# Will this change to a Trainium2 kernel pass its check?

The kernel runs 3 model parts in a row (beit, dsv2, gptneo) on the 8 cores of one Trainium2 chip. It is written with Tile and Bass and kept as a source tree under src/, which a build step joins into one file. The check builds it, runs it in the instruction-level simulator with the race detector on, and compares the outputs with a reference. The source before the change passes.

## The change

~~~diff
--- a/src/beit/finish.py
+++ b/src/beit/finish.py
@@ -8,7 +8,7 @@
 def parts(t):
     return t.y0p0, t.y0p1, t.y0p2, t.y0p3
 def piece(nc, arena, c, t, s, p):
-    ls, g = first_column("beit_ls_m"), first_column("dsv2_g_a")
+    ls = first_column("beit_ls_m")
     y, part, ks = arena.bank(SUM[p], 128), (t.yall0, t.yall1, t.yall2, t.yall3)[p], slice(2 * p, 2 * p + 2)
     own = parts(t)[p]
     accumulate(nc, y, ((c.eye[:], part[:, r, :, :]) for r in range(8))).then_inc(s.pe, 1)
@@ -17,14 +17,10 @@
         last = nc.vector.scalar_tensor_tensor(own[:, k % 2, :], y[:, (k % 2) * 64:(k % 2 + 1) * 64], c.cols_a[:, ls + k:ls + k + 1],
                                               t.x1bT[:, k, :], ALU.mult, ALU.add)
     last.then_inc(s.dve, 1)
-    nc.vector.wait_ge(s.dve, 3 * p + 1)
+    nc.vector.wait_ge(s.dve, 2 * p + 1)
     nc.vector.tensor_tensor(t.sq[:, ks, :], own[:], own[:], ALU.mult).then_inc(s.dve, 1)
-    for half in range(2):
-        gains = c.cols_b[:, g + 8 * half + 2 * p:g + 8 * half + 2 * p + 2].unsqueeze(2).broadcast_to([128, 2, 64])
-        nc.vector.tensor_tensor(t.y0g[:, half, ks, :], own[:], gains, ALU.mult)
-    nc.vector.tensor_copy(t.y0T[:, :, ks, :], own[:].unsqueeze(1).broadcast_to([128, 2, 2, 64])).then_inc(s.dve, 1)
 def squares(nc, arena, c, t, s, p):
-    nc.tensor.wait_ge(s.dve, 3 * p + 2)
+    nc.tensor.wait_ge(s.dve, 2 * p + 2)
     for k in (2 * p, 2 * p + 1):
         row = nc.tensor.matmul(arena.bank(6, 64), c.ones[:], t.sq[:, k, :], start=k == 0, stop=k == 7)
         col = nc.tensor.matmul(arena.bank(7, 1, rows=64), t.sq[:, k, :], c.ones[:, 0:1], start=k == 0, stop=k == 7)
@@ -33,18 +29,16 @@
     for p in range(4):
         piece(nc, arena, c, t, s, p)
         if p:
+            latents.project(nc, arena, parts(t)[p - 1], d, s, p - 1)
             squares(nc, arena, c, t, s, p - 1)
-        if p in (1, 2):
-            latents.project(nc, arena, t, d, s, p - 1)
+    for last in latents.project(nc, arena, parts(t)[3], d, s, 3):
+        last.then_inc(s.pe, 1)
     squares(nc, arena, c, t, s, 3).then_inc(s.pe, 1)
-    latents.project(nc, arena, t, d, s, 2)
-    for last in latents.project(nc, arena, t, d, s, 3):
-        last.then_inc(s.pe, 1)
-    nc.scalar.wait_ge(s.pe, 5)
+    nc.scalar.wait_ge(s.pe, 7)
     inv_root(nc, s, 0, t.rinv[:], arena.bank(6, 64), c.eps6[:], 1.0 / 1024)
     r = d.small[0:64, 0:1]
     inv_root(nc, s, 2, r, arena.bank(7, 1, rows=64), c.eps6[0:64, :], 1.0 / 1024)
-    return 7, 4, 12, 0
+    return 7, 4, 8, 0
 def rows(nc, arena, c, t, pieces, s):
     for i, bank in enumerate(ROWS):
         tp = arena.bank16(bank)
--- a/src/beit/plan.py
+++ b/src/beit/plan.py
@@ -37,7 +37,6 @@
     "beit.ysrc2": ("down", 12288, [128, 8, 2, 64], BF16),
     "beit.ysrc3": ("down", 14336, [128, 8, 2, 64], BF16),
     "beit.hid": ("down", 24576, [128, 4, 512], BF16),
-    "beit.y0T": ("act", 11264, [128, 2, 8, 64], BF16),
     "beit.y0p0": ("act", 8192, [128, 2, 64], BF16),
     "beit.y0p1": ("act", 8448, [128, 2, 64], BF16),
     "beit.y0p2": ("act", 8704, [128, 2, 64], BF16),
@@ -47,7 +46,6 @@
     "beit.yrow2": ("raw", 27648, [128, 1024], BF16),
     "beit.yrow3": ("const", 7296, [128, 1024], BF16),
     "beit.sq": ("act", 6656, [128, 8, 64], BF16),
-    "beit.y0g": ("act", 4096, [128, 2, 8, 64], BF16),
     "beit.rinv": ("act", 7680, [128, 64], F32),
     "beit.stats": ("act", 13312, [128, 4, 2, 6], F32),
     "beit.aggr": ("act", 13504, [128, 4, 2], F32),
--- a/src/beit/stages.py
+++ b/src/beit/stages.py
@@ -16,11 +16,14 @@
         at = k.load(done, "beit.x0", "beit.lsr")
         pid = nc.sync.partition_id()
         at = stream.rows(nc, k.s, done, (*loads.own_rows(t, k.ins, pid), *dsv2_loads.own_rows(d, k.ins, pid)), [t.xown, d.kcs], at)
-        k.load(done, "dsv2.wqr", "dsv2.wg0", at)
+        at = k.load(done, "dsv2.wqr", "dsv2.wqr", at)
+        at = stream.rows(nc, k.s, done, dsv2_loads.own_tiles(d, k.ins, pid), [d.gown, d.wkvo], at)
+        k.load(done, "beit.wo", "dsv2.lift", at)
     consts.build(nc, k.c)
-    with k.tc.tile_critical(name="pid", done={(k.s.pool, 1): []}):
-        k.pid = nc.gpsimd.partition_id()
+    with k.tc.tile_critical(name="pid", done={(k.s.pool, 1): [], (k.s.dve, 1): []}):
+        k.pid, k.on_dve = nc.gpsimd.partition_id(), nc.vector.partition_id()
         nc.gpsimd.nop().then_inc(k.s.pool, 1)
+        nc.vector.nop().then_inc(k.s.dve, 1)
 def vectors(k):
     arena, c, s, t, done = k.arena, k.c, k.s, k.b, {}
     with k.tc.tile_critical(name="beit_vec", done=done):
@@ -41,15 +44,16 @@
                              t.gb, c.eye, c.flip, c.ones, c.first, c.rows_a, c.rows_b, c.eps6, *arena.banks])
 def feed_forward(k):
     nc, tc, arena, c, s, t = k.nc, k.tc, k.arena, k.c, k.s, k.b
-    land = [t.mixr, t.hall0, t.hall1, t.yall0, t.yall1, t.yall2, t.yall3, *dsv2.landing(k), k.d.rall]
-    with tc.collective(replica_groups=EVERY, shared_outs=[x[:] for x in land], sems=12) as cc:
+    land = [t.mixr, t.hall0, t.hall1, t.yall0, t.yall1, t.yall2, t.yall3, k.d.hT, k.d.rall, k.d.wkv]
+    with tc.collective(replica_groups=EVERY, shared_outs=[x[:] for x in land], sems=13) as cc:
         scatter(cc, 0, t.mixr[:], t.mixT[:], "R p (S c) -> S p R c")
-        dsv2.fold_query(k)
+        dsv2.fold(k)
+        gather(cc, 12, k.d.wkv[:], k.d.wkvs[:])
         vectors(k)
         done = {}
         with tc.tile_critical(name="beit_out", done=done):
             nc.sync.wait_ge(s.pe, 1)
-            k.load(done, "dsv2.wkvr2", "dsv2.lift")
+            k.load(done, "beit.wdn", "dsv2.wg0")
             warm(nc, arena, c, 4, 8)
             at = out_proj.project(nc, arena, c, t, s)
             warm(nc, arena, c, 4, 8)
@@ -65,7 +69,7 @@
         done = {}
         with tc.tile_critical(name="beit_mlp", done=done):
             nc.sync.wait_ge(s.pe, 1)
-            k.load(done, "beit.wdn", "dsv2.wo")
+            k.load(done, "dsv2.wo", "dsv2.wg2")
             warm(nc, arena, c, 6, 12)
             at = mlp.up(nc, arena, c, t, s)
             done[(s.pe, at[0])] = [t.wup[:], t.hall0[:], t.hall1[:]]
@@ -85,15 +89,15 @@
     with tc.tile_critical(name="beit_end", done=done):
         nc.scalar.preload_act_table_set("natural_log_exp_and_others")
         at = finish.run(nc, arena, c, t, k.d, s)
-        done.update({(s.dve, 3 * p + 1): [y[:]] for p, y in enumerate(finish.parts(t))})
+        done.update({(s.dve, 2 * p + 1): [y[:]] for p, y in enumerate(finish.parts(t))})
         done[(s.act, 2)] = [t.rinv[:]]
-        settle(done, s, at, [t.yall0, t.yall1, t.yall2, t.yall3, t.y0g, t.y0T, t.x1bT, t.sq, k.d.wkvr, k.d.small,
-                             c.eye, c.ones, c.cols_a, c.cols_b, c.eps6, *arena.banks])
+        settle(done, s, at, [t.yall0, t.yall1, t.yall2, t.yall3, t.x1bT, t.sq, k.d.wkv, k.d.small,
+                             c.eye, c.ones, c.cols_a, c.eps6, *arena.banks])
 def rows(k):
     arena, t, s, done, pieces = k.arena, k.b, k.s, {}, dsv2.landing(k)
     with k.tc.tile_critical(name="beit_rows", done=done):
         at = finish.rows(k.nc, arena, k.c, t, pieces, s)
-        settle(done, s, at, [*pieces, *finish.row_tiles(t), k.c.eye, *[arena.banks[i] for i in finish.ROWS]])
+        settle(done, s, at, [k.d.hT, *finish.row_tiles(t), k.c.eye, *[arena.banks[i] for i in finish.ROWS]])
 def output(k):
     for i, rows in enumerate(finish.row_tiles(k.b)):
         k.out(k.outs[0][i * 128:(i + 1) * 128, :], rows[:])
--- a/src/common/order.py
+++ b/src/common/order.py
@@ -1,11 +1,10 @@
 ORDER = (
     "beit.x0", "beit.x1", "beit.x2", "beit.x3", "beit.wq", "beit.wk", "beit.wv", "beit.hank0", "beit.hank1", "beit.bor", "beit.lsr",
     "dsv2.wqr", "beit.wo", "beit.wup",
-    "dsv2.cos", "dsv2.sin", "dsv2.grow",
-    "dsv2.wkvr0", "dsv2.wkvr1", "dsv2.wg0",
-    "dsv2.wkvr2", "dsv2.wkvr3", "dsv2.lift",
-    "beit.wdn", "dsv2.wo",
-    "gptneo.k0", "gptneo.k1", "dsv2.wu0",
+    "dsv2.cos", "dsv2.sin", "dsv2.grow", "dsv2.lift",
+    "beit.wdn", "dsv2.wg0",
+    "dsv2.wo", "dsv2.wg2",
+    "gptneo.k0", "gptneo.k1", "dsv2.wu0", "dsv2.wu2",
     "dsv2.wg1", "dsv2.wu1", "dsv2.sg1", "dsv2.su1", "dsv2.wd0", "dsv2.wd1", "dsv2.wd2", "dsv2.wd3",
     "gptneo.wq", "gptneo.wk", "gptneo.wv", "gptneo.v0", "gptneo.v1", "gptneo.wo",
 )
--- a/src/dsv2/attention.py
+++ b/src/dsv2/attention.py
@@ -1,11 +1,14 @@
+import concourse.bass as bass
 from concourse import mybir
 from src.common.consts import first_column
 from src.common.softmax import attend
 ALU = mybir.AluOpType
-def scale_residual(nc, c, t, s):
+def residual(nc, c, t, s, pid):
     g = first_column("dsv2_g_m")
+    nc.vector.tensor_copy(t.resid[:].unsqueeze(1), t.hT[:, bass.ds(pid % 4, 1), 2:8, :, :]).then_inc(s.dve, 1)
+    nc.vector.wait_ge(s.dve, 1)
     for m in range(2):
-        nc.vector.tensor_scalar(t.residg[:, m, :].rearrange("p (r c) -> p r c", r=6), t.resid[:, 2:8, m, :],
+        nc.vector.tensor_scalar(t.residg[:, m, :].rearrange("p (r c) -> p r c", r=6), t.resid[:, :, m, :],
                                 c.cols_b[:, g + m:g + m + 1], None, ALU.mult)
 def run(nc, arena, c, t, s, at):
     def scores(tiles):
--- a/src/dsv2/config.py
+++ b/src/dsv2/config.py
@@ -1,5 +1,5 @@
 SCALE = 0.093819419
 HID_TILES = [128] * 6 + [112]
-SPLIT = 384
+SPLIT = 256, 384
 HALVES = slice(0, 192), slice(192, 384)
 
--- a/src/dsv2/experts.py
+++ b/src/dsv2/experts.py
@@ -7,7 +7,7 @@
 ACT = mybir.ActivationFunctionType
 def half(nc, arena, t, s, w, name, bank, j, m, tokens=slice(0, 384)):
     n = HID_TILES[j]
-    for part in {0: (f"w{name}0",), 3: (f"w{name}1",), 5: (f"s{name}1",)}.get(j, ()) if m == 0 else ():
+    for part in {0: (f"w{name}0",), 2: (f"w{name}2",), 3: (f"w{name}1",), 5: (f"s{name}1",)}.get(j, ()) if m == 0 else ():
         load = NUMBER["dsv2." + part]
         nc.tensor.wait_ge(s.ring[load % RING], 16 * (load // RING + 1))
     for r in range(8):
--- a/src/dsv2/latents.py
+++ b/src/dsv2/latents.py
@@ -1,21 +1,14 @@
 from concourse import mybir
 from src.common.consts import first_column
 from src.common.norms import inv_root
-from src.common.order import NUMBER
-from src.common.sems import RING
 ALU = mybir.AluOpType
 ACT = mybir.ActivationFunctionType
-def project(nc, arena, b, t, s, p):
-    for part in (p // 2 * 2, p // 2 * 2 + 1) if p % 2 == 0 else ():
-        load = NUMBER[f"dsv2.wkvr{part}"]
-        nc.tensor.wait_ge(s.ring[load % RING], 16 * (load // RING + 1))
-    nc.tensor.wait_ge(s.dve, 3 * p + 3)
+def project(nc, arena, y0, t, s, p):
+    nc.tensor.wait_ge(s.dve, 2 * p + 1)
     last = []
     for out, cols in ((arena.bank(0, rows=64), slice(0, 512)), (arena.bank(3, 64, rows=64), slice(512, 576))):
         for k in (2 * p, 2 * p + 1):
-            for half in range(2):
-                mm = nc.tensor.matmul(out, b.y0g[:, half, k, :], t.wkvr[:, 8 * half + k, cols],
-                                      start=k == 0 and half == 0, stop=k == 7 and half == 1)
+            mm = nc.tensor.matmul(out, y0[:, k % 2, :], t.wkv[:, k, cols], start=k == 0, stop=k == 7)
         last.append(mm)
     return last
 def norm(nc, arena, c, t, s):
--- a/src/dsv2/lift.py
+++ b/src/dsv2/lift.py
@@ -1,9 +1,9 @@
 from src.common.order import NUMBER
 from src.common.pe import accumulate, empty
 from src.common.sems import RING
-from src.dsv2.attention import scale_residual
-def run(nc, arena, c, t, s):
-    scale_residual(nc, c, t, s)
+from src.dsv2.attention import residual
+def run(nc, arena, c, t, s, pid):
+    residual(nc, c, t, s, pid)
     nc.vector.tensor_copy(t.latv[:].rearrange("p k (r c) -> p k r c", r=6),
                           t.lat[:, 2:8, 0:4, :].rearrange("p r k c -> p k r c")).then_inc(s.dve, 1)
     load = NUMBER["dsv2.lift"]
@@ -13,7 +13,7 @@
         accumulate(nc, out, ((t.lift[:, k, h * 256:h * 256 + 128], t.lat[:, 2:8, k, :]) for k in range(4))).then_inc(s.pe, 1)
         nc.scalar.wait_ge(s.pe, h + 1)
         empty(nc, s, True, t.kn[:, h, :], out)
-    nc.tensor.wait_ge(s.dve, 1)
+    nc.tensor.wait_ge(s.dve, 2)
     for j in range(3):
         out = arena.bank((5, 6, 3)[j], 256)
         if j == 2:
@@ -22,5 +22,5 @@
         accumulate(nc, out, ((t.latv[:, k, j * 128:(j + 1) * 128], v[:, k, :, :]) for k in range(4))).then_inc(s.pe, 1)
         nc.vector.wait_ge(s.pe, 3 + j)
         empty(nc, s, False, t.v[:, j, :], out)
-    return 5, 2, 4, 0
+    return 5, 2, 5, 0
 
--- a/src/dsv2/loads.py
+++ b/src/dsv2/loads.py
@@ -6,13 +6,10 @@
     out = {"dsv2.wqr": (t.wqr[:], tiles(ins["dsv2_w_q"][:, :]), t.wqr),
            "dsv2.lift": (t.lift[:], tiles(ins["dsv2_w_lift"][:, :]), t.lift),
            "dsv2.wo": (t.wo[:], tiles(ins["dsv2_w_o"][:, :]), t.wo)}
-    for n, first in enumerate((0, 8, 4, 12)):
-        k = slice(first, first + 4)
-        out[f"dsv2.wkvr{n}"] = (t.wkvr[:, k, :], tiles(ins["dsv2_w_kv"][:, :])[:, k, :], t.wkvr)
     for w, name, a, b in ((t.wg, "g", "dsv2_w_gate", "dsv2_w_sg"), (t.wu, "u", "dsv2_w_up", "dsv2_w_su")):
         expert = tiles(ins[a][0, :, :])
-        out[f"dsv2.w{name}0"] = (w[:, :, 0:SPLIT], expert[:, :, 0:SPLIT], w)
-        out[f"dsv2.w{name}1"] = (w[:, :, SPLIT:704], expert[:, :, SPLIT:704], w)
+        for part, cols in (("0", slice(0, SPLIT[0])), ("2", slice(*SPLIT)), ("1", slice(SPLIT[1], 704))):
+            out[f"dsv2.w{name}{part}"] = (w[:, :, cols], expert[:, :, cols], w)
         out[f"dsv2.s{name}1"] = (w[:, :, 704:880], tiles(ins[b][:, :]), w)
     down, shared = ins["dsv2_w_down"], ins["dsv2_w_sd"]
     out["dsv2.wd0"] = (t.wd[:, 0:5, :], tiles(down[0, 0:640, :]), t.wd)
@@ -27,4 +24,9 @@
     own = bass.ds((pid * 64 + 256) % 384, 64)
     for q, name in ((0, "cos"), (3, "sin")):
         yield t.kcs[:, q * 32:(q + 1) * 32], ins["dsv2_" + name][own, :]
+def own_tiles(t, ins, pid):
+    for n in range(2):
+        rows = bass.ds(pid * 128 + 1024 * n, 128)
+        yield t.gown[:, n:n + 1], ins["dsv2_g_a"][rows].unsqueeze(1)
+        yield t.wkvo[:, n, :], ins["dsv2_w_kv"][rows, :]
 
--- a/src/dsv2/out_proj.py
+++ b/src/dsv2/out_proj.py
@@ -26,7 +26,7 @@
         for tokens in parts:
             cores = slice(tokens.start // 64, tokens.stop // 64)
             last = nc.vector.tensor_tensor(t.x2T[:, m, tokens].rearrange("p (r c) -> p r c", c=64),
-                                           where(m, tokens).rearrange("p (r c) -> p r c", c=64), t.resid[:, 2:8, m, :][:, cores, :], ALU.add)
+                                           where(m, tokens).rearrange("p (r c) -> p r c", c=64), t.resid[:, cores, m, :], ALU.add)
         last.then_inc(s.dve, 1)
         nc.vector.wait_ge(s.dve, dve + 1)
         nc.vector.tensor_tensor(t.sq[:, m, :], t.x2T[:, m, :], t.x2T[:, m, :], ALU.mult).then_inc(s.dve, 1)
--- a/src/dsv2/plan.py
+++ b/src/dsv2/plan.py
@@ -1,7 +1,9 @@
 from src.common.arena import BF16, F32
 TABLE = {
     "dsv2.wqr": ("raw", 0, [128, 16, 384], BF16),
-    "dsv2.wkvr": ("raw", 12288, [128, 16, 576], BF16),
+    "dsv2.wkv": ("raw", 12288, [128, 8, 576], BF16),
+    "dsv2.wkvo": ("raw", 21504, [128, 2, 576], BF16),
+    "dsv2.wkvs": ("raw", 23808, [128, 576], BF16),
     "dsv2.wqc": ("attn", 0, [128, 8, 512], BF16),
     "dsv2.lift": ("attn", 17408, [128, 4, 512], BF16),
     "dsv2.wo": ("attn", 21504, [128, 16, 256], BF16),
@@ -9,6 +11,9 @@
     "dsv2.wu": ("up", 0, [128, 16, 880], BF16),
     "dsv2.wd": ("down", 0, [128, 7, 2048], BF16),
     "dsv2.diag": ("act", 2048, [128, 16, 128], BF16),
+    "dsv2.down": ("act", 6144, [128, 2, 128], BF16),
+    "dsv2.gown": ("const", 9984, [128, 2], BF16),
+    "dsv2.gownf": ("const", 10016, [128, 2], F32),
     "dsv2.qtab": ("const", 3200, [128, 384], F32),
     "dsv2.cs": ("const", 4736, [128, 3, 128], BF16),
     "dsv2.kcs": ("const", 5504, [64, 128], BF16),
@@ -20,16 +25,13 @@
     "dsv2.krot": ("const", 8960, [64, 2, 64], BF16),
     "dsv2.ktmp": ("const", 9216, [64, 2, 64], F32),
     "dsv2.small": ("const", 9728, [128, 64], F32),
-    "dsv2.hT0": ("attn", 8192, [128, 8, 2, 64], BF16),
-    "dsv2.hT1": ("attn", 10240, [128, 8, 2, 64], BF16),
-    "dsv2.hT2": ("attn", 12288, [128, 8, 2, 64], BF16),
-    "dsv2.hT3": ("attn", 14336, [128, 8, 2, 64], BF16),
+    "dsv2.hT": ("attn", 8192, [128, 4, 8, 2, 64], BF16),
     "dsv2.rall": ("act", 0, [1, 8, 64], F32),
     "dsv2.rq": ("act", 2048, [128, 384], F32),
     "dsv2.lat": ("early", 8192, [128, 8, 5, 64], BF16),
     "dsv2.mix0": ("early", 13312, [128, 8, 384], BF16),
     "dsv2.mix1": ("early", 19456, [128, 8, 384], BF16),
-    "dsv2.resid": ("early", 25600, [128, 8, 2, 64], BF16),
+    "dsv2.resid": ("early", 25600, [128, 6, 2, 64], BF16),
     "dsv2.qn": ("early", 27648, [128, 2, 384], BF16),
     "dsv2.qr": ("early", 29184, [128, 2, 384], BF16),
     "dsv2.kn": ("early", 30720, [128, 2, 384], BF16),
--- a/src/dsv2/query.py
+++ b/src/dsv2/query.py
@@ -3,7 +3,7 @@
 ALU = mybir.AluOpType
 BANKS = (4, 1, 2, 7)
 def piece(nc, arena, t, p, outputs=range(4)):
-    h = (t.hT0, t.hT1, t.hT2, t.hT3)[p]
+    h = t.hT[:, p, :, :, :]
     for n in outputs:
         for k in range(2):
             mm = nc.tensor.matmul(arena.bank(BANKS[n], 384), t.wqc[:, 2 * p + k, n * 128:(n + 1) * 128], h[:, 2:8, k, :],
--- a/src/dsv2/stages.py
+++ b/src/dsv2/stages.py
@@ -7,14 +7,11 @@
 from src.common.warm import warm
 from src.dsv2 import attention as mix
 from src.dsv2.config import HALVES
-from src.dsv2.start import landing
 from src.dsv2 import down as out_sums, experts as hidden, finish as total, latents, lift, out_proj, query
 from src.gptneo import stages as gptneo
 def attention(k):
-    nc, tc, arena, c, s, t, b = k.nc, k.tc, k.arena, k.c, k.s, k.d, k.b
-    hT = landing(k)
-    with tc.collective(replica_groups=EVERY, shared_outs=[x[:] for x in (t.resid, t.lat, t.mix0, t.mix1)], sems=4) as cc:
-        scatter(cc, 2, beit.flat(t.resid), b.y0T[:].rearrange("p d (s k) c -> p (d s) (k c)", k=2))
+    nc, tc, arena, c, s, t = k.nc, k.tc, k.arena, k.c, k.s, k.d
+    with tc.collective(replica_groups=EVERY, shared_outs=[x[:] for x in (t.lat, t.mix0, t.mix1)], sems=3) as cc:
         done = {}
         with tc.tile_critical(name="dsv2_entry", done=done):
             nc.sync.wait_ge(s.pe, 3)
@@ -28,16 +25,16 @@
             at = query.roots(nc, arena, c, t, s, at)
             done[(s.dve, at[2])] = [arena.banks[3][:]]
             at = query.last_piece(nc, arena, t, s, at)
-            settle(done, s, at, [t.wqc, t.latn, t.ktmp, t.krot, t.kcs, t.small, *hT, t.rall, t.rq, t.qn, t.qr, t.qtab,
+            settle(done, s, at, [t.wqc, t.latn, t.ktmp, t.krot, t.kcs, t.small, t.hT, t.rall, t.rq, t.qn, t.qr, t.qtab,
                                  c.eye, c.ones32, c.cols_b, c.eps6, *[arena.banks[i] for i in (1, 2, 4, 7)]])
-        gather(cc, 3, beit.flat(t.lat), t.lsrc[:].rearrange("p k c -> p (k c)"))
+        gather(cc, 2, beit.flat(t.lat), t.lsrc[:].rearrange("p k c -> p (k c)"))
         beit.rows(k)
         done = {}
         with tc.tile_critical(name="dsv2_mix", done=done):
-            at = lift.run(nc, arena, c, t, s)
+            at = lift.run(nc, arena, c, t, s, k.on_dve)
             at, first = mix.run(nc, arena, c, t, s, at)
             done[(s.act, first)] = [t.mixs0[:]]
-            settle(done, s, at, [t.lat, t.latv, t.lift, t.kn, t.v, t.qn, t.qr, t.p, t.pt, t.small, t.mixs1, t.resid, t.residg,
+            settle(done, s, at, [t.lat, t.latv, t.lift, t.kn, t.v, t.qn, t.qr, t.p, t.pt, t.small, t.mixs1, t.hT, t.resid, t.residg,
                                  c.eye, c.mask, c.cols_b, *arena.banks])
         for h, (dst, src) in enumerate(((t.mix0, t.mixs0), (t.mix1, t.mixs1))):
             gather(cc, h, dst[:], src[:])
--- a/src/dsv2/start.py
+++ b/src/dsv2/start.py
@@ -1,7 +1,11 @@
 from src.common.sems import settle
 from src.dsv2 import config, weights
-def fold_query(k):
+def fold(k):
     s, t, done = k.s, k.d, {}
+    with k.tc.tile_critical(name="dsv2_fold", done=done):
+        at = weights.fold_own(k.nc, k.arena, k.c, t, s, (0, 0, 0, 0))
+        settle(done, s, at, [t.gown, t.gownf, t.down, t.wkvo, t.wkvs, k.c.eye, k.arena.banks[3], k.arena.banks[7]])
+    done = {}
     with k.tc.tile_critical(name="dsv2_fold_q", done=done):
         at = weights.fold_query(k.nc, k.arena, k.c, t, s)
         settle(done, s, at, [t.diag, t.wqr, t.wqc, k.c.eye, k.c.cols_b, *[k.arena.banks[i] for i in (0, 1, 2, 6)]])
@@ -11,5 +15,5 @@
         at = weights.tables(k.nc, k.arena, k.c, t, s, config.SCALE)
         settle(done, s, at, [t.cs, t.cst, t.kcs, t.grow, t.gates, t.qtab, k.c.eye, k.c.ones, k.arena.banks[1], k.arena.banks[7]])
 def landing(k):
-    return k.d.hT0, k.d.hT1, k.d.hT2, k.d.hT3
+    return [k.d.hT[:, p, :, :, :] for p in range(4)]
 
--- a/src/dsv2/weights.py
+++ b/src/dsv2/weights.py
@@ -1,7 +1,7 @@
 from concourse import mybir
 from src.common.consts import first_column
 from src.common.order import NUMBER
-from src.common.pe import empty, turn
+from src.common.pe import accumulate, empty, turn
 from src.common.sems import RING
 ALU = mybir.AluOpType
 def diagonals(nc, c, t, s):
@@ -30,6 +30,24 @@
     nc.vector.tensor_copy(w[:, :, :, 192:224], w[:, :, :, 160:192])
     nc.vector.tensor_copy(w[:, :, :, 224:256], w[:, :, :, 128:160]).then_inc(s.dve, 1)
     return 8, 4, 13, 0
+def fold_own(nc, arena, c, t, s, at):
+    pe, act, dve, pool = at
+    nc.vector.wait_ge(s.rows, 128)
+    nc.vector.tensor_copy(t.gownf[:], t.gown[:]).then_inc(s.dve, 1)
+    nc.vector.wait_ge(s.dve, dve + 1)
+    for n in range(2):
+        last = nc.vector.tensor_scalar(t.down[:, n, :], c.eye[:], t.gownf[:, n:n + 1], None, ALU.mult)
+    last.then_inc(s.dve, 1)
+    nc.tensor.wait_ge(s.rows, 128)
+    nc.tensor.wait_ge(s.dve, dve + 2)
+    for bank, cols in ((7, slice(0, 512)), (3, slice(512, 576))):
+        out = arena.bank(bank, cols.stop - cols.start)
+        accumulate(nc, out, ((t.down[:, n, :], t.wkvo[:, n, cols]) for n in range(2))).then_inc(s.pe, 1)
+    nc.scalar.wait_ge(s.pe, pe + 1)
+    empty(nc, s, True, t.wkvs[:, 0:512], arena.bank(7))
+    nc.vector.wait_ge(s.pe, pe + 2)
+    empty(nc, s, False, t.wkvs[:, 512:576], arena.bank(3, 64))
+    return pe + 2, act + 1, dve + 3, pool
 def tables(nc, arena, c, t, s, scale):
     for name, engine in (("grow", nc.tensor), ("cos", nc.vector), ("sin", nc.vector)):
         load = NUMBER["dsv2." + name]
~~~

## Review

The diff changes the load ranges in src/beit/stages.py, adds a second stream.rows call for own_tiles, and reorders ORDER in src/common/order.py. This look asks which lines define load, rows, ring and RING, and where s.rows is waited on.

~~~text
$ grep -rnE 's\.rows|\.load\(|def load|def rows|RING|stream\.|k\.pid|on_dve|landing|shared_outs' src
src/gptneo/attention.py:3:from src.common.sems import RING
src/gptneo/attention.py:29:        nc.tensor.wait_ge(s.ring[load % RING], 16 * (load // RING + 1))
src/gptneo/weights.py:3:from src.common.sems import RING
src/gptneo/weights.py:7:    nc.tensor.wait_ge(s.ring[load % RING], 16 * (load // RING + 1))
src/gptneo/out_proj.py:5:from src.common.sems import RING
src/gptneo/out_proj.py:12:    nc.tensor.wait_ge(s.ring[load % RING], 16 * (load // RING + 1))
src/gptneo/loads.py:3:def loads(t, ins):
src/gptneo/qkv.py:4:from src.common.sems import RING
src/gptneo/qkv.py:10:    nc.tensor.wait_ge(s.ring[load % RING], 16 * (load // RING + 1))
src/schedule.py:23:    def load(self, done, first, last, at=0):
src/schedule.py:24:        return stream.issue(self.nc, self.s, self.loads, done, first, last, at)
src/common/stream.py:2:from src.common.sems import RING
src/common/stream.py:7:        if n >= RING:
src/common/stream.py:8:            nc.sync.wait_ge(s.ring[n % RING], 16 * (n // RING))
src/common/stream.py:9:        nc.sync.dma_start(dst, src).then_inc(s.ring[n % RING], 16)
src/common/stream.py:13:def rows(nc, s, done, pairs, tensors, at):
src/common/stream.py:15:        nc.sync.dma_start(dst, src).then_inc(s.rows, 16)
src/common/consts.py:48:def load_columns(nc, c, s, ins):
src/common/consts.py:54:def load_first(nc, c, s, ins):
src/common/sems.py:1:RING = 24
src/common/sems.py:8:        self.ring = [tc.alloc_semaphore(f"ring{i}") for i in range(RING)]
src/beit/stages.py:16:        at = k.load(done, "beit.x0", "beit.lsr")
src/beit/stages.py:18:        at = stream.rows(nc, k.s, done, (*loads.own_rows(t, k.ins, pid), *dsv2_loads.own_rows(d, k.ins, pid)), [t.xown, d.kcs], at)
src/beit/stages.py:19:        k.load(done, "dsv2.wqr", "dsv2.wg0", at)
src/beit/stages.py:22:        k.pid = nc.gpsimd.partition_id()
src/beit/stages.py:44:    land = [t.mixr, t.hall0, t.hall1, t.yall0, t.yall1, t.yall2, t.yall3, *dsv2.landing(k), k.d.rall]
src/beit/stages.py:45:    with tc.collective(replica_groups=EVERY, shared_outs=[x[:] for x in land], sems=12) as cc:
src/beit/stages.py:52:            k.load(done, "dsv2.wkvr2", "dsv2.lift")
src/beit/stages.py:68:            k.load(done, "beit.wdn", "dsv2.wo")
src/beit/stages.py:79:        for p, (dst, src) in enumerate(zip(dsv2.landing(k), finish.parts(t))):
src/beit/stages.py:92:def rows(k):
src/beit/stages.py:93:    arena, t, s, done, pieces = k.arena, k.b, k.s, {}, dsv2.landing(k)
src/beit/norm_in.py:4:from src.common.sems import RING
src/beit/norm_in.py:12:    nc.vector.wait_ge(s.ring[load % RING], 16 * (load // RING + 1))
src/beit/mlp.py:5:from src.common.sems import RING
src/beit/mlp.py:11:    nc.tensor.wait_ge(s.ring[load % RING], 16 * (load // RING + 1))
src/beit/mlp.py:28:    nc.tensor.wait_ge(s.ring[load % RING], 16 * (load // RING + 1))
src/beit/finish.py:48:def rows(nc, arena, c, t, pieces, s):
src/beit/attention.py:5:from src.common.sems import RING
src/beit/attention.py:13:        nc.tensor.wait_ge(s.ring[n % RING], 16 * (n // RING + 1))
(74 lines in all)
~~~

The loader is in src/common/stream.py, with RING = 24 from src/common/sems.py and a wait on an earlier turn of the same ring semaphore; lines with s.rows waits lay beyond the forty printed. This look reads that file: what do load and rows register as done, and does a later load range depend on an earlier one?

~~~text
$ cat -n src/common/stream.py | sed -n '1,25p'
1	from src.common.order import NUMBER, ORDER
2	from src.common.sems import RING
3	def issue(nc, s, loads, done, first, last, at=0):
4	    numbers = range(NUMBER[first], NUMBER[last] + 1)
5	    for i, n in enumerate(numbers):
6	        dst, src, tensor = loads[ORDER[n]]
7	        if n >= RING:
8	            nc.sync.wait_ge(s.ring[n % RING], 16 * (n // RING))
9	        nc.sync.dma_start(dst, src).then_inc(s.ring[n % RING], 16)
10	        nc.sync.nop().then_inc(s.sp, 1)
11	        done[(s.sp, at + i + 1)] = [tensor[:]]
12	    return at + len(numbers)
13	def rows(nc, s, done, pairs, tensors, at):
14	    for dst, src in pairs:
15	        nc.sync.dma_start(dst, src).then_inc(s.rows, 16)
16	    nc.sync.nop().then_inc(s.sp, 1)
17	    done[(s.sp, at + 1)] = [x[:] for x in tensors]
18	    return at + 1
~~~

The first grep pointed to src/beit/stages.py lines 16 to 92 for all load ranges of the BEiT part. This look reads the file's stages: what stands before every load?

~~~text
$ cat -n src/beit/stages.py | sed -n '1,80p'
1	from src.beit import attention as mix
2	from src.beit import finish, loads, mlp, norm_in, out_proj, qkv
3	from src.common import consts, stream
4	from src.common.exchange import EVERY, gather, scatter
5	from src.common.sems import settle
6	from src.common.warm import warm
7	from src.dsv2 import loads as dsv2_loads
8	from src.dsv2 import start as dsv2
9	def flat(x):
10	    return x[:].rearrange("p r k c -> p r (k c)")
11	def start(k):
12	    nc, t, d = k.nc, k.b, k.d
13	    nc.scalar.preload_act_table_set("natural_log_exp_and_others")
14	    done = {}
15	    with k.tc.tile_critical(name="loads_in", done=done):
16	        at = k.load(done, "beit.x0", "beit.lsr")
17	        pid = nc.sync.partition_id()
18	        at = stream.rows(nc, k.s, done, (*loads.own_rows(t, k.ins, pid), *dsv2_loads.own_rows(d, k.ins, pid)), [t.xown, d.kcs], at)
19	        k.load(done, "dsv2.wqr", "dsv2.wg0", at)
20	    consts.build(nc, k.c)
21	    with k.tc.tile_critical(name="pid", done={(k.s.pool, 1): []}):
22	        k.pid = nc.gpsimd.partition_id()
23	        nc.gpsimd.nop().then_inc(k.s.pool, 1)
24	def vectors(k):
25	    arena, c, s, t, done = k.arena, k.c, k.s, k.b, {}
26	    with k.tc.tile_critical(name="beit_vec", done=done):
27	        at = out_proj.vectors(k.nc, arena, c, t, s)
28	        settle(done, s, at, [t.lsa, t.lsr, t.bls, c.cols_a, c.ones, arena.banks[3]])
29	def attention(k):
30	    nc, tc, arena, c, s, t = k.nc, k.tc, k.arena, k.c, k.s, k.b
31	    done = {}
32	    with tc.tile_critical(name="beit_in", done=done):
33	        warm(nc, arena, c, 5, 12)
34	        consts.load_first(nc, c, s, k.ins)
35	        consts.load_columns(nc, c, s, k.ins)
36	        at = norm_in.run(nc, arena, c, t, s)
37	        done.update({(s.dve, at[2] + 1): [c.cols_a[:]], (s.dve, at[2] + 3): [c.cols_b[:]]})
38	        at = qkv.run(nc, arena, c, t, s, at)
39	        at = mix.run(nc, arena, c, t, s, at)
40	        settle(done, s, at, [t.x, t.h, t.hT, t.stats, t.aggr, t.small, t.wq, t.wk, t.wv, t.qT, t.kT, t.v, t.p, t.pt, t.mixT, t.hank,
41	                             t.gb, c.eye, c.flip, c.ones, c.first, c.rows_a, c.rows_b, c.eps6, *arena.banks])
42	def feed_forward(k):
43	    nc, tc, arena, c, s, t = k.nc, k.tc, k.arena, k.c, k.s, k.b
44	    land = [t.mixr, t.hall0, t.hall1, t.yall0, t.yall1, t.yall2, t.yall3, *dsv2.landing(k), k.d.rall]
45	    with tc.collective(replica_groups=EVERY, shared_outs=[x[:] for x in land], sems=12) as cc:
46	        scatter(cc, 0, t.mixr[:], t.mixT[:], "R p (S c) -> S p R c")
47	        dsv2.fold_query(k)
48	        vectors(k)
49	        done = {}
50	        with tc.tile_critical(name="beit_out", done=done):
51	            nc.sync.wait_ge(s.pe, 1)
52	            k.load(done, "dsv2.wkvr2", "dsv2.lift")
53	            warm(nc, arena, c, 4, 8)
54	            at = out_proj.project(nc, arena, c, t, s)
55	            warm(nc, arena, c, 4, 8)
56	            at = out_proj.norm(nc, arena, c, t, s, at)
57	            done[(s.act, at[1])] = [t.hs0[:]]
58	            done[(s.dve, at[2])] = [t.hs1[:]]
59	            at = out_proj.turn_residual(nc, arena, c, t, s, at)
60	            settle(done, s, at, [t.mixr, t.wo, t.lsa, t.xown, t.bor, t.x1, t.stats, t.aggr, t.small, t.hn, t.x1bT, t.bls, c.eye, c.eye32, c.halves, c.ones,
61	                                 c.cols_a, c.eps6, *[arena.banks[i] for i in (0, 2, 3, 4, 5, 7)]])
62	        for p in range(2):
63	            gather(cc, 1 + p, flat((t.hall0, t.hall1)[p]), (t.hs0, t.hs1)[p][:].rearrange("p k c -> p (k c)"))
64	        dsv2.tables(k)
65	        done = {}
66	        with tc.tile_critical(name="beit_mlp", done=done):
67	            nc.sync.wait_ge(s.pe, 1)
68	            k.load(done, "beit.wdn", "dsv2.wo")
69	            warm(nc, arena, c, 6, 12)
70	            at = mlp.up(nc, arena, c, t, s)
71	            done[(s.pe, at[0])] = [t.wup[:], t.hall0[:], t.hall1[:]]
72	            at = mlp.down(nc, arena, t, s, at)
73	            for p, y in enumerate((t.ysrc0, t.ysrc1, t.ysrc2, t.ysrc3)):
74	                done.setdefault((s.act, at[1] - 6 + 2 * p), []).append(y[:])
75	            settle(done, s, at, [t.wdn, t.hid, c.cols_a, c.ones, c.eye, *arena.banks])
76	        for p in range(4):
77	            scatter(cc, 3 + p, flat((t.yall0, t.yall1, t.yall2, t.yall3)[p]), flat((t.ysrc0, t.ysrc1, t.ysrc2, t.ysrc3)[p]))
78	        last_sums(k)
79	        for p, (dst, src) in enumerate(zip(dsv2.landing(k), finish.parts(t))):
80	            gather(cc, 7 + p, flat(dst), src[:].rearrange("p k c -> p (k c)"))
~~~

The diff adds, removes or reshapes tiles in src/beit/plan.py and src/dsv2/plan.py, in regions raw, act, const, attn and early. This look reads the first 60 lines of the DSV2 table: which tiles lie at the bytes now taken by dsv2.wkvo, dsv2.wkvs, dsv2.down, dsv2.gown and dsv2.hT?

~~~text
$ cat -n src/dsv2/plan.py | sed -n '1,60p'
1	from src.common.arena import BF16, F32
2	TABLE = {
3	    "dsv2.wqr": ("raw", 0, [128, 16, 384], BF16),
4	    "dsv2.wkvr": ("raw", 12288, [128, 16, 576], BF16),
5	    "dsv2.wqc": ("attn", 0, [128, 8, 512], BF16),
6	    "dsv2.lift": ("attn", 17408, [128, 4, 512], BF16),
7	    "dsv2.wo": ("attn", 21504, [128, 16, 256], BF16),
8	    "dsv2.wg": ("gate", 0, [128, 16, 880], BF16),
9	    "dsv2.wu": ("up", 0, [128, 16, 880], BF16),
10	    "dsv2.wd": ("down", 0, [128, 7, 2048], BF16),
11	    "dsv2.diag": ("act", 2048, [128, 16, 128], BF16),
12	    "dsv2.qtab": ("const", 3200, [128, 384], F32),
13	    "dsv2.cs": ("const", 4736, [128, 3, 128], BF16),
14	    "dsv2.kcs": ("const", 5504, [64, 128], BF16),
15	    "dsv2.cst": ("const", 7936, [128, 2, 96], BF16),
16	    "dsv2.grow": ("const", 8960, [1, 384], BF16),
17	    "dsv2.gates": ("const", 5760, [128, 2, 384], BF16),
18	    "dsv2.lsrc": ("const", 7296, [128, 5, 64], BF16),
19	    "dsv2.latn": ("const", 7936, [64, 512], BF16),
20	    "dsv2.krot": ("const", 8960, [64, 2, 64], BF16),
21	    "dsv2.ktmp": ("const", 9216, [64, 2, 64], F32),
22	    "dsv2.small": ("const", 9728, [128, 64], F32),
23	    "dsv2.hT0": ("attn", 8192, [128, 8, 2, 64], BF16),
24	    "dsv2.hT1": ("attn", 10240, [128, 8, 2, 64], BF16),
25	    "dsv2.hT2": ("attn", 12288, [128, 8, 2, 64], BF16),
26	    "dsv2.hT3": ("attn", 14336, [128, 8, 2, 64], BF16),
27	    "dsv2.rall": ("act", 0, [1, 8, 64], F32),
28	    "dsv2.rq": ("act", 2048, [128, 384], F32),
29	    "dsv2.lat": ("early", 8192, [128, 8, 5, 64], BF16),
30	    "dsv2.mix0": ("early", 13312, [128, 8, 384], BF16),
31	    "dsv2.mix1": ("early", 19456, [128, 8, 384], BF16),
32	    "dsv2.resid": ("early", 25600, [128, 8, 2, 64], BF16),
33	    "dsv2.qn": ("early", 27648, [128, 2, 384], BF16),
34	    "dsv2.qr": ("early", 29184, [128, 2, 384], BF16),
35	    "dsv2.kn": ("early", 30720, [128, 2, 384], BF16),
36	    "dsv2.v": ("early", 32256, [128, 3, 256], BF16),
37	    "dsv2.pt": ("early", 33792, [128, 2, 3, 384], BF16),
38	    "dsv2.p": ("early", 38400, [128, 3, 384], BF16),
39	    "dsv2.latv": ("act", 2048, [128, 4, 384], BF16),
40	    "dsv2.mixs0": ("act", 5120, [128, 384], BF16),
41	    "dsv2.mixs1": ("act", 5888, [128, 384], BF16),
42	    "dsv2.x2T": ("raw", 24576, [128, 2, 384], F32),
43	    "dsv2.residg": ("act", 6656, [128, 2, 384], BF16),
44	    "dsv2.xgs0": ("early", 35328, [128, 192], BF16),
45	    "dsv2.xgs1": ("early", 35712, [128, 192], BF16),
46	    "dsv2.xgs2": ("early", 36096, [128, 384], BF16),
47	    "dsv2.sq": ("early", 36864, [128, 2, 384], BF16),
48	    "dsv2.ssrow": ("early", 38400, [1, 384], F32),
49	    "dsv2.x2n": ("act", 5376, [128, 3, 256], F32),
50	    "dsv2.xg0": ("early", 0, [128, 8, 384], BF16),
51	    "dsv2.xg1": ("early", 6144, [128, 8, 384], BF16),
52	    "dsv2.ssall": ("early", 40960, [8, 384], F32),
53	    "dsv2.rst": ("early", 27648, [128, 384], F32),
54	    "dsv2.rstg": ("early", 29184, [128, 2, 384], F32),
55	    "dsv2.t1": ("early", 32256, [128, 2, 384], F32),
56	    "dsv2.t2": ("early", 35328, [128, 2, 384], F32),
57	    "dsv2.sil": ("early", 38400, [128, 2, 384], BF16),
58	    "dsv2.hid": ("act", 0, [128, 7, 384], BF16),
59	    "dsv2.ysrc0": ("early", 13312, [128, 2048], BF16),
60	    "dsv2.ysrc1": ("early", 17408, [128, 2048], BF16),
~~~

The BEiT table's tiles share the regions raw, act, const and down with the DSV2 ones. This look asks which BEiT tiles lie at those offsets.

~~~text
$ cat -n src/beit/plan.py | sed -n '1,60p'
1	from src.common.arena import BF16, F32
2	TABLE = {
3	    "beit.wq": ("early", 0, [128, 8, 128], BF16),
4	    "beit.wk": ("early", 2048, [128, 8, 128], BF16),
5	    "beit.wv": ("early", 4096, [128, 8, 128], BF16),
6	    "beit.wo": ("early", 6144, [128, 8, 1024], BF16),
7	    "beit.wup": ("early", 22528, [128, 8, 512], BF16),
8	    "beit.wdn": ("early", 30720, [128, 4, 1024], BF16),
9	    "beit.hank": ("early", 38912, [128, 2, 896], BF16),
10	    "beit.x": ("down", 0, [128, 4, 1024], BF16),
11	    "beit.h": ("down", 8192, [128, 4, 1024], BF16),
12	    "beit.hT": ("down", 16384, [128, 8, 512], BF16),
13	    "beit.qT": ("down", 24576, [128, 512], BF16),
14	    "beit.kT": ("down", 25600, [128, 512], BF16),
15	    "beit.v": ("down", 26624, [128, 4, 128], BF16),
16	    "beit.mixT": ("down", 27648, [128, 512], BF16),
17	    "beit.pt": ("down", 8192, [128, 2, 4, 512], BF16),
18	    "beit.p": ("act", 2048, [128, 3, 512], BF16),
19	    "beit.x1": ("down", 16384, [128, 512], F32),
20	    "beit.hn": ("down", 18432, [128, 512], BF16),
21	    "beit.xown": ("up", 0, [128, 512], BF16),
22	    "beit.lsa": ("up", 1024, [128, 512], BF16),
23	    "beit.bor": ("up", 2048, [1, 1024], BF16),
24	    "beit.lsr": ("up", 4096, [1, 1024], BF16),
25	    "beit.hs0": ("act", 8192, [128, 4, 64], BF16),
26	    "beit.hs1": ("act", 8704, [128, 4, 64], BF16),
27	    "beit.x1bT": ("act", 9216, [128, 8, 64], F32),
28	    "beit.hall0": ("up", 10240, [128, 8, 4, 64], BF16),
29	    "beit.hall1": ("up", 14336, [128, 8, 4, 64], BF16),
30	    "beit.yall0": ("up", 18432, [128, 8, 2, 64], BF16),
31	    "beit.yall1": ("up", 20480, [128, 8, 2, 64], BF16),
32	    "beit.yall2": ("up", 22528, [128, 8, 2, 64], BF16),
33	    "beit.yall3": ("up", 24576, [128, 8, 2, 64], BF16),
34	    "beit.mixr": ("up", 26624, [128, 8, 64], BF16),
35	    "beit.ysrc0": ("down", 8192, [128, 8, 2, 64], BF16),
36	    "beit.ysrc1": ("down", 10240, [128, 8, 2, 64], BF16),
37	    "beit.ysrc2": ("down", 12288, [128, 8, 2, 64], BF16),
38	    "beit.ysrc3": ("down", 14336, [128, 8, 2, 64], BF16),
39	    "beit.hid": ("down", 24576, [128, 4, 512], BF16),
40	    "beit.y0T": ("act", 11264, [128, 2, 8, 64], BF16),
41	    "beit.y0p0": ("act", 8192, [128, 2, 64], BF16),
42	    "beit.y0p1": ("act", 8448, [128, 2, 64], BF16),
43	    "beit.y0p2": ("act", 8704, [128, 2, 64], BF16),
44	    "beit.y0p3": ("act", 8960, [128, 2, 64], BF16),
45	    "beit.yrow0": ("act", 8448, [128, 1024], BF16),
46	    "beit.yrow1": ("act", 10496, [128, 1024], BF16),
47	    "beit.yrow2": ("raw", 27648, [128, 1024], BF16),
48	    "beit.yrow3": ("const", 7296, [128, 1024], BF16),
49	    "beit.sq": ("act", 6656, [128, 8, 64], BF16),
50	    "beit.y0g": ("act", 4096, [128, 2, 8, 64], BF16),
51	    "beit.rinv": ("act", 7680, [128, 64], F32),
52	    "beit.stats": ("act", 13312, [128, 4, 2, 6], F32),
53	    "beit.aggr": ("act", 13504, [128, 4, 2], F32),
54	    "beit.small": ("act", 13568, [128, 64], F32),
55	    "beit.gb": ("act", 13856, [128, 2, 8], F32),
56	    "beit.bls": ("act", 13824, [128, 8], F32),
57	}
~~~

Tables: new dsv2.hT at attn 8192 spans the old hT0 to hT3; dsv2.down at act 6144 lies past diag, ends at 6656 where beit.sq begins, and shares bytes with dsv2.mixs1 and dsv2.x2n. issue in stream.py issues only the named range, and the diff puts dsv2.wu2 after dsv2.wu0 in ORDER. From the hunk in src/dsv2/stages.py: do its load ranges cover dsv2.wu2, and what stands before them?

~~~text
$ cat -n src/dsv2/stages.py | sed -n '1,80p'
1	from contextlib import contextmanager
2	from src.beit import stages as beit
3	from src.beit.finish import row_tiles as beit_rows
4	from src.common.counts import Counts, finish
5	from src.common.exchange import EVERY, credit, gather, hold, scatter
6	from src.common.sems import settle
7	from src.common.warm import warm
8	from src.dsv2 import attention as mix
9	from src.dsv2.config import HALVES
10	from src.dsv2.start import landing
11	from src.dsv2 import down as out_sums, experts as hidden, finish as total, latents, lift, out_proj, query
12	from src.gptneo import stages as gptneo
13	def attention(k):
14	    nc, tc, arena, c, s, t, b = k.nc, k.tc, k.arena, k.c, k.s, k.d, k.b
15	    hT = landing(k)
16	    with tc.collective(replica_groups=EVERY, shared_outs=[x[:] for x in (t.resid, t.lat, t.mix0, t.mix1)], sems=4) as cc:
17	        scatter(cc, 2, beit.flat(t.resid), b.y0T[:].rearrange("p d (s k) c -> p (d s) (k c)", k=2))
18	        done = {}
19	        with tc.tile_critical(name="dsv2_entry", done=done):
20	            nc.sync.wait_ge(s.pe, 3)
21	            k.load(done, "gptneo.k0", "dsv2.wu0")
22	            at = latents.norm(nc, arena, c, t, s)
23	            query.piece(nc, arena, t, 0)
24	            query.piece(nc, arena, t, 1)
25	            at = latents.turn(nc, arena, c, t, s, at)
26	            done[(s.dve, at[2])] = [t.lsrc[:], arena.banks[0][:], arena.banks[5][:]]
27	            query.piece(nc, arena, t, 2)
28	            at = query.roots(nc, arena, c, t, s, at)
29	            done[(s.dve, at[2])] = [arena.banks[3][:]]
30	            at = query.last_piece(nc, arena, t, s, at)
31	            settle(done, s, at, [t.wqc, t.latn, t.ktmp, t.krot, t.kcs, t.small, *hT, t.rall, t.rq, t.qn, t.qr, t.qtab,
32	                                 c.eye, c.ones32, c.cols_b, c.eps6, *[arena.banks[i] for i in (1, 2, 4, 7)]])
33	        gather(cc, 3, beit.flat(t.lat), t.lsrc[:].rearrange("p k c -> p (k c)"))
34	        beit.rows(k)
35	        done = {}
36	        with tc.tile_critical(name="dsv2_mix", done=done):
37	            at = lift.run(nc, arena, c, t, s)
38	            at, first = mix.run(nc, arena, c, t, s, at)
39	            done[(s.act, first)] = [t.mixs0[:]]
40	            settle(done, s, at, [t.lat, t.latv, t.lift, t.kn, t.v, t.qn, t.qr, t.p, t.pt, t.small, t.mixs1, t.resid, t.residg,
41	                                 c.eye, c.mask, c.cols_b, *arena.banks])
42	        for h, (dst, src) in enumerate(((t.mix0, t.mixs0), (t.mix1, t.mixs1))):
43	            gather(cc, h, dst[:], src[:])
44	        for h in range(2):
45	            gptneo.keys(k, h)
46	def experts(k):
47	    nc, tc, arena, c, s, t = k.nc, k.tc, k.arena, k.c, k.s, k.d
48	    with tc.collective(replica_groups=EVERY, shared_outs=[x[:] for x in (t.xg0, t.xg1, t.ssall)], sems=4) as cc:
49	        done = {}
50	        with tc.tile_critical(name="dsv2_out", done=done):
51	            warm(nc, arena, c, 3, 3)
52	            at = out_proj.run(nc, arena, c, t, s)
53	            done.update({(s.dve, 1): [t.xgs0[:]], (s.dve, 2): [t.xgs1[:]], (s.dve, 5): [t.xgs2[:]], (s.dve, 7): [t.x2T[:]]})
54	            settle(done, s, at, [t.wo, t.mix0, t.mix1, t.resid, t.residg, t.sq, t.ssrow, c.ones, c.eye, c.cols_b,
55	                                 *[arena.banks[i] for i in (0, 1, 2, 3, 4)]])
56	        for i, tokens in enumerate(HALVES):
57	            gather(cc, i, t.xg0[:, :, tokens], (t.xgs0, t.xgs1)[i][:])
58	        gather(cc, 2, t.xg1[:], t.xgs2[:])
59	        gather(cc, 3, t.ssall[:], t.ssrow[:], "R p c -> S (R p) c")
60	    done = {}
61	    with tc.tile_critical(name="dsv2_x2rows", done=done):
62	        at = total.residual_rows(nc, arena, c, t, s)
63	        settle(done, s, at, [t.x2T, t.x2n, c.eye32, arena.banks[5], arena.banks[6]])
64	    done = {}
65	    with tc.tile_critical(name="dsv2_up", done=done):
66	        nc.sync.wait_ge(s.pe, 1)
67	        k.load(done, "dsv2.wg1", "gptneo.wo")
68	        warm(nc, arena, c, 7, 8)
69	        at = hidden.up(nc, arena, c, t, s)
70	        settle(done, s, at, [t.xg0, t.xg1, t.wg, t.wu, t.ssall, t.rst, t.rstg, t.gates, t.t1, t.t2, t.sil, t.hid, c.ones, c.eye, c.ones32,
71	                             c.eps6, *[arena.banks[i] for i in (0, 1, 2, 3, 4, 7)]])
72	@contextmanager
73	def sums(k):
74	    t, g = k.d, k.g
75	    land = [t.yall0, t.yall1, t.y16all, t.y1all0, t.y1all1, t.y1all2, g.oall]
76	    with k.tc.collective(replica_groups=EVERY, shared_outs=[x[:] for x in land], sems=9) as cc:
77	        yield cc
78	def last_tokens(k, cc):
79	    nc, arena, s, t = k.nc, k.arena, k.s, k.d
80	    done = {}
~~~

stream.rows raises s.rows by 16 a pair and new fold_own waits for 128, that is 8 pairs. This look asks which lines wait on the rows semaphore and on dsv2 ring loads, and which pairs own_rows yields.

~~~text
$ grep -rnE 's\.rows|self\.rows|def own_rows|yield |NUMBER\[|SPLIT' src
src/gptneo/attention.py:28:    for load in (NUMBER["gptneo.v0"], NUMBER["gptneo.v1"]):
src/gptneo/weights.py:6:    load = NUMBER[f"gptneo.k{h}"]
src/gptneo/out_proj.py:11:    load = NUMBER["gptneo.wo"]
src/gptneo/qkv.py:9:    w, load = getattr(t, name), NUMBER["gptneo." + name]
src/common/stream.py:4:    numbers = range(NUMBER[first], NUMBER[last] + 1)
src/common/stream.py:15:        nc.sync.dma_start(dst, src).then_inc(s.rows, 16)
src/common/sems.py:5:        self.rows = tc.alloc_semaphore("rows")
src/beit/norm_in.py:11:    load, var, rstd = NUMBER[f"beit.x{i}"], t.aggr[:, i, 1:2], t.small[:, i:i + 1]
src/beit/mlp.py:10:    load = NUMBER["beit.wup"]
src/beit/mlp.py:27:    load = NUMBER["beit.wdn"]
src/beit/attention.py:12:    for n in (NUMBER["beit.hank0"], NUMBER["beit.hank1"]):
src/beit/out_proj.py:16:    for load in (NUMBER["beit.bor"], NUMBER["beit.lsr"]):
src/beit/out_proj.py:24:    load = NUMBER["beit.wo"]
src/beit/out_proj.py:33:    nc.vector.wait_ge(s.rows, 64)
src/beit/loads.py:18:def own_rows(t, ins, pid):
src/beit/loads.py:21:        yield t.xown[64 * n:64 * n + 64, :], x[:, 512 * n:512 * n + 512]
src/beit/qkv.py:13:    for n in (NUMBER["beit.wq"], NUMBER["beit.wk"]):
src/beit/qkv.py:36:        load = NUMBER["beit.wv"]
src/dsv2/stages.py:77:        yield cc
src/dsv2/down.py:11:        load = NUMBER["dsv2." + part]
src/dsv2/experts.py:11:        load = NUMBER["dsv2." + part]
src/dsv2/latents.py:10:        load = NUMBER[f"dsv2.wkvr{part}"]
src/dsv2/config.py:3:SPLIT = 384
src/dsv2/lift.py:9:    load = NUMBER["dsv2.lift"]
src/dsv2/weights.py:15:    load = NUMBER["dsv2.wqr"]
src/dsv2/weights.py:35:        load = NUMBER["dsv2." + name]
src/dsv2/weights.py:43:    nc.vector.wait_ge(s.rows, 64)
src/dsv2/out_proj.py:11:    load = NUMBER["dsv2.wo"]
src/dsv2/loads.py:2:from src.dsv2.config import SPLIT
src/dsv2/loads.py:14:        out[f"dsv2.w{name}0"] = (w[:, :, 0:SPLIT], expert[:, :, 0:SPLIT], w)
src/dsv2/loads.py:15:        out[f"dsv2.w{name}1"] = (w[:, :, SPLIT:704], expert[:, :, SPLIT:704], w)
src/dsv2/loads.py:26:def own_rows(t, ins, pid):
src/dsv2/loads.py:29:        yield t.kcs[:, q * 32:(q + 1) * 32], ins["dsv2_" + name][own, :]
~~~

Line 21 of src/dsv2/stages.py ends at dsv2.wu0 and line 67 begins at dsv2.wg1, so neither covers dsv2.wu2. Hazards: a missing load and its ring wait, s.rows counts 64 against 128, shared bytes for down, gown, wkvo, wkvs, hT, and lost waits on SP. The first list was cut: which load calls exist in src/?

~~~text
$ grep -rnE 'k\.load\(|\.issue\(|dma_start\(|\.loads\b|NUMBER =' src
src/schedule.py:22:        self.loads = beit_loads.loads(self.b, ins) | dsv2_loads.loads(self.d, ins) | gptneo_loads.loads(self.g, ins)
src/schedule.py:24:        return stream.issue(self.nc, self.s, self.loads, done, first, last, at)
src/schedule.py:26:        self.nc.sync.dma_start(dst, src)
src/common/stream.py:9:        nc.sync.dma_start(dst, src).then_inc(s.ring[n % RING], 16)
src/common/stream.py:15:        nc.sync.dma_start(dst, src).then_inc(s.rows, 16)
src/common/order.py:12:NUMBER = {name: n for n, name in enumerate(ORDER)}
src/common/consts.py:52:            nc.scalar.dma_start(rows[at:at + n, :], ins[key][:].rearrange("(k p) -> k p", p=P)).then_inc(sem, 16)
src/common/consts.py:56:        nc.scalar.dma_start(c.first[:, n, :], ins[key][:].rearrange("(p k) -> p k", k=8)).then_inc(s.first, 16)
src/beit/stages.py:16:        at = k.load(done, "beit.x0", "beit.lsr")
src/beit/stages.py:19:        k.load(done, "dsv2.wqr", "dsv2.wg0", at)
src/beit/stages.py:52:            k.load(done, "dsv2.wkvr2", "dsv2.lift")
src/beit/stages.py:68:            k.load(done, "beit.wdn", "dsv2.wo")
src/dsv2/stages.py:21:            k.load(done, "gptneo.k0", "dsv2.wu0")
src/dsv2/stages.py:67:        k.load(done, "dsv2.wg1", "gptneo.wo")
~~~

The other side of the load ranges is the waiting reader. The diff adds j = 2 with w{name}2 in half of src/dsv2/experts.py. This look asks on which engine it waits, and whether both g and u reach j = 2 with m = 0.

~~~text
$ cat -n src/dsv2/experts.py | sed -n '1,60p'
1	from concourse import mybir
2	from src.common.norms import inv_root
3	from src.common.order import NUMBER
4	from src.common.sems import RING
5	from src.dsv2.config import HALVES, HID_TILES
6	ALU = mybir.AluOpType
7	ACT = mybir.ActivationFunctionType
8	def half(nc, arena, t, s, w, name, bank, j, m, tokens=slice(0, 384)):
9	    n = HID_TILES[j]
10	    for part in {0: (f"w{name}0",), 3: (f"w{name}1",), 5: (f"s{name}1",)}.get(j, ()) if m == 0 else ():
11	        load = NUMBER["dsv2." + part]
12	        nc.tensor.wait_ge(s.ring[load % RING], 16 * (load // RING + 1))
13	    for r in range(8):
14	        mm = nc.tensor.matmul(arena.bank(bank, 384, rows=n)[:, tokens], w[:, 2 * r + m, j * 128:j * 128 + n], (t.xg0, t.xg1)[m][:, r, tokens],
15	                              start=m == 0 and r == 0 and tokens.start == 0, stop=m == 1 and r == 7)
16	    return mm
17	def inverse_root(nc, arena, c, t, s):
18	    ss = arena.bank(4, 384)
19	    nc.tensor.matmul(ss, c.ones32[0:8, :], t.ssall[:], start=True, stop=True).then_inc(s.pe, 1)
20	    nc.scalar.wait_ge(s.pe, 3)
21	    inv_root(nc, s, 0, t.rst[:], ss, c.eps6[:], 1.0 / 2048)
22	    nc.vector.wait_ge(s.act, 2)
23	    for i in range(2):
24	        nc.vector.tensor_tensor(t.rstg[:, i, :], t.rst[:], t.gates[:, i, :], ALU.mult).then_inc(s.dve, 1)
25	def up(nc, arena, c, t, s):
26	    for tokens in HALVES:
27	        for j in range(2):
28	            half(nc, arena, t, s, t.wg, "g", j, j, 0, tokens)
29	            half(nc, arena, t, s, t.wu, "u", 2 + j, j, 0, tokens)
30	    for j, n in enumerate(HID_TILES):
31	        b = j % 2
32	        if j >= 2:
33	            nc.tensor.wait_ge(s.dve, 3 * (j - 2) + 3)
34	            half(nc, arena, t, s, t.wg, "g", b, j, 0)
35	        half(nc, arena, t, s, t.wg, "g", b, j, 1).then_inc(s.pe, 1)
36	        if j >= 2:
37	            nc.tensor.wait_ge(s.dve, 3 * (j - 2) + 4)
38	            half(nc, arena, t, s, t.wu, "u", 2 + b, j, 0)
39	        half(nc, arena, t, s, t.wu, "u", 2 + b, j, 1).then_inc(s.pe, 1)
40	        if j == 0:
41	            inverse_root(nc, arena, c, t, s)
42	        of_gate, of_up = (1, 2) if j == 0 else (2 * j + 2, 2 * j + 3)
43	        t1, t2, sil = t.t1[0:n, b, :], t.t2[0:n, b, :], t.sil[0:n, b, :]
44	        scale = t.rst[0:n, :] if j == 6 else t.rstg[0:n, 1 if j == 5 else 0, :]
45	        nc.vector.wait_ge(s.pe, of_gate)
46	        if j == 0:
47	            nc.vector.wait_ge(s.dve, 2)
48	        nc.vector.tensor_tensor(t1, arena.bank(b, 384, rows=n), t.rst[0:n, :], ALU.mult).then_inc(s.dve, 1)
49	        nc.scalar.wait_ge(s.dve, 3 * j + 3)
50	        nc.scalar.activation(sil, t1, ACT.Silu).then_inc(s.act, 1)
51	        nc.vector.wait_ge(s.pe, of_up)
52	        nc.vector.tensor_tensor(t2, arena.bank(2 + b, 384, rows=n), scale, ALU.mult).then_inc(s.dve, 1)
53	        nc.vector.wait_ge(s.act, j + 3)
54	        nc.vector.wait_ge(s.dve, 3 * j + 4)
55	        nc.vector.tensor_tensor(t.hid[0:n, j, :], t2, sil, ALU.mult).then_inc(s.dve, 1)
56	    return 15, 9, 23, 0
~~~

dsv2.gown and gownf are placed at const 9984 and 10016, past dsv2.small, which ends at 9728 + 64 * 4 = 9984; wkvo and wkvs lie in raw from 21504 to 24960. Which entries of other tables lie in const, raw and act, and how large are the regions?

~~~text
$ grep -rnE '"(const|raw|act)"' src/common
src/common/arena.py:6:    "const": (0, 10752),
src/common/arena.py:11:    "raw": (125440, 30720),
src/common/arena.py:13:    "act": (198656, 13984),
src/common/counts.py:2:    ENGINES = ("pe", "act", "dve", "pool")
src/common/consts.py:6:    "const.eye": ("const", 0, [P, P], BF16),
src/common/consts.py:7:    "const.flip": ("const", 256, [P, P], BF16),
src/common/consts.py:8:    "const.ones": ("const", 512, [P, P], BF16),
src/common/consts.py:9:    "const.mask": ("const", 768, [P, P], BF16),
src/common/consts.py:10:    "const.eye32": ("const", 1024, [P, P], F32),
src/common/consts.py:11:    "const.ones32": ("const", 1536, [P, P], F32),
src/common/consts.py:12:    "const.halves": ("const", 10240, [P, P], F32),
src/common/consts.py:13:    "const.rows_a": ("const", 2048, [P, P], BF16),
src/common/consts.py:14:    "const.rows_b": ("const", 2304, [P, P], BF16),
src/common/consts.py:15:    "const.cols_a": ("const", 2560, [P, 64], F32),
src/common/consts.py:16:    "const.cols_b": ("const", 2816, [P, 64], F32),
src/common/consts.py:17:    "const.first": ("const", 3136, [P, 2, 8], BF16),
src/common/consts.py:18:    "const.eps6": ("const", 3072, [P, 1], F32),
src/common/consts.py:19:    "const.eps5": ("const", 3104, [P, 1], F32),
src/common/sems.py:4:        self.pe, self.act, self.dve, self.pool, self.sp = (tc.alloc_semaphore(n) for n in ("pe", "act", "dve", "pool", "sp"))
~~~

The s.rows list shows waits for 64 in src/beit/out_proj.py line 33 and src/dsv2/weights.py line 43, both on the vector engine, against 128 in the new fold_own. What does line 43 of src/dsv2/weights.py stand in?

~~~text
$ cat -n src/dsv2/weights.py | sed -n '1,70p'
1	from concourse import mybir
2	from src.common.consts import first_column
3	from src.common.order import NUMBER
4	from src.common.pe import empty, turn
5	from src.common.sems import RING
6	ALU = mybir.AluOpType
7	def diagonals(nc, c, t, s):
8	    g = first_column("dsv2_g_a")
9	    for k in range(8):
10	        for j in (k, 8 + k):
11	            d = nc.vector.tensor_scalar(t.diag[:, j, :], c.eye[:], c.cols_b[:, g + j:g + j + 1], None, ALU.mult)
12	        d.then_inc(s.dve, 1)
13	    return 0, 0, 8, 0
14	def fold_query(nc, arena, c, t, s):
15	    load = NUMBER["dsv2.wqr"]
16	    nc.tensor.wait_ge(s.ring[load % RING], 16 * (load // RING + 1))
17	    diagonals(nc, c, t, s)
18	    for k in range(8):
19	        out = arena.bank((0, 2, 1, 6)[k % 4], 384)
20	        if k >= 4:
21	            nc.tensor.wait_ge((s.act, s.dve)[k % 2], k // 2 - 1 + 8 * (k % 2))
22	        nc.tensor.wait_ge(s.dve, k + 1)
23	        nc.tensor.matmul(out, t.diag[:, k, :], t.wqr[:, k, :], start=True, stop=False)
24	        nc.tensor.matmul(out, t.diag[:, 8 + k, :], t.wqr[:, 8 + k, :], start=False, stop=True).then_inc(s.pe, 1)
25	        (nc.scalar, nc.vector)[k % 2].wait_ge(s.pe, k + 1)
26	        empty(nc, s, k % 2 == 0, t.wqc[:, k, :].rearrange("p (h c) -> p h c", h=2)[:, :, 0:192], out.rearrange("p (h c) -> p h c", h=2))
27	    w = t.wqc[:, :, :].rearrange("p k (h c) -> p k h c", h=2)
28	    nc.vector.wait_ge(s.act, 4)
29	    nc.vector.wait_ge(s.dve, 12)
30	    nc.vector.tensor_copy(w[:, :, :, 192:224], w[:, :, :, 160:192])
31	    nc.vector.tensor_copy(w[:, :, :, 224:256], w[:, :, :, 128:160]).then_inc(s.dve, 1)
32	    return 8, 4, 13, 0
33	def tables(nc, arena, c, t, s, scale):
34	    for name, engine in (("grow", nc.tensor), ("cos", nc.vector), ("sin", nc.vector)):
35	        load = NUMBER["dsv2." + name]
36	        engine.wait_ge(s.ring[load % RING], 16 * (load // RING + 1))
37	    gates = arena.bank(1, 384)
38	    nc.tensor.matmul(gates, c.ones[0:1, :], t.grow[:], start=True, stop=True).then_inc(s.pe, 1)
39	    cos, sin = (t.cst[:, n, :].rearrange("p (i c) -> p i c", i=3) for n in range(2))
40	    nc.vector.tensor_copy(t.cs[:, :, 0:64].rearrange("p i (d c) -> p i d c", d=2), cos.unsqueeze(2).broadcast_to([128, 3, 2, 32]))
41	    nc.vector.tensor_copy(t.cs[:, :, 96:128], sin)
42	    nc.vector.tensor_scalar(t.cs[:, :, 64:96], sin, -1.0, None, ALU.mult).then_inc(s.dve, 1)
43	    nc.vector.wait_ge(s.rows, 64)
44	    nc.vector.tensor_copy(t.kcs[:, 32:64], t.kcs[:, 0:32])
45	    nc.vector.tensor_scalar(t.kcs[:, 64:96], t.kcs[:, 96:128], -1.0, None, ALU.mult)
46	    nc.vector.memset(t.gates[64:128, 1, :], 1.0)
47	    out = arena.bank16(7)
48	    nc.tensor.wait_ge(s.dve, 1)
49	    turn(nc, out, (t.cs[:, i, :] for i in range(3)), c.eye).then_inc(s.pe, 1)
50	    nc.vector.wait_ge(s.pe, 1)
51	    nc.vector.tensor_copy(t.gates[:, 0, :], gates)
52	    nc.vector.tensor_copy(t.gates[0:64, 1, :], gates[0:64, :])
53	    nc.vector.wait_ge(s.pe, 2)
54	    nc.vector.tensor_scalar(t.qtab[:].rearrange("c (p i) -> c i p", i=3), out[:, 0:384].rearrange("c (i p) -> c i p", i=3),
55	                            scale, None, ALU.mult).then_inc(s.dve, 1)
56	    return 2, 0, 2, 0
~~~

Const is 10752 bytes, halves starts at 10240, so gownf (10016 to 10024) fits. After the change no load call has dsv2.wu2 in its range. The s.rows total needs the BEiT pairs: does own_rows in src/beit/loads.py yield two, giving 2 + 2 + 4 = 8 pairs and 128?

~~~text
$ cat -n src/beit/loads.py | sed -n '1,30p'
1	import concourse.bass as bass
2	from src.beit import config
3	def tiles(ap):
4	    return ap.rearrange("(k p) n -> p k n", p=128)
5	def windows(ins, h):
6	    row = ins["beit_pos_bias"][h:h + 1, 0:config.HANKEL]
7	    return bass.AP(tensor=row.tensor, offset=row.offset, ap=[[1, 128], [1, config.HANKEL]])
8	def loads(t, ins):
9	    out = {f"beit.x{i}": (t.x[:, i, :], ins["beit_x"][i * 128:(i + 1) * 128, :], t.x) for i in range(4)}
10	    out |= {f"beit.hank{h}": (t.hank[:, h, :], windows(ins, h), t.hank) for h in range(2)}
11	    for name, w, key in (("wq", t.wq, "w_q"), ("wk", t.wk, "w_k"), ("wv", t.wv, "w_v")):
12	        out["beit." + name] = (w[:], ins["beit_" + key][:, :].rearrange("(p k) n -> p k n", k=8), w)
13	    for name, w, key in (("wo", t.wo, "w_o"), ("wup", t.wup, "w_up"), ("wdn", t.wdn, "w_down")):
14	        out["beit." + name] = (w[:], tiles(ins["beit_" + key][:, :]), w)
15	    for name, row, key in (("bor", t.bor, "b_o"), ("lsr", t.lsr, "ls_a")):
16	        out["beit." + name] = (row[:], ins["beit_" + key][:].unsqueeze(0), row)
17	    return out
18	def own_rows(t, ins, pid):
19	    x = ins["beit_x"][bass.ds(pid * 64, 64), :]
20	    for n in range(2):
21	        yield t.xown[64 * n:64 * n + 64, :], x[:, 512 * n:512 * n + 512]
~~~

src/beit/loads.py lines 18 to 21 yield two pairs, so rows reaches (2 + 2 + 4) * 16 = 128. The load calls omit dsv2.wu2, number 25, while PE would wait for ring[1] at 32. What does the check report for the changed kernel?

## Verdict

1. The change splits the dsv2 gate and up weights in three and puts dsv2.wu2 between dsv2.wu0 and dsv2.wg1 in ORDER. stream.py lines 4 to 11 issue just the named range.
2. Before, src/dsv2/stages.py line 21 loaded gptneo.k0 to dsv2.wu0, and line 67 went on from dsv2.wg1, with no gap. The diff leaves both lines alone. The grep over src/ shows six k.load calls; with the diff's new ranges none of them covers dsv2.wu2.
3. experts.half waits on PE at j = 2, m = 0 for wu2 (line 38 of experts.py). NUMBER is 25, RING is 24: ring[1] must reach 16 * (25 // 24 + 1) = 32. Load 1, beit.x1, gives 16; ORDER has 40 names, so no other load maps to ring[1]. PE stops, and the vector wait for its product never ends: deadlock. This risk weighs most.
4. s.rows: 2 + 2 + 4 pairs give 128. fold_own waits for 128 on DVE and PE; the waits for 64 (beit/out_proj.py line 33, weights.py line 43) are also on DVE, likely after it in program order. The final engine order was not read, so this is open with low weight.
5. const: small ends at 9984, gownf at 10024, halves starts at 10240: closed. raw: wkvs ends at 24960 and shares bytes with x2T from 24576, which likely comes later; open. The life of act 6144 to 6656 (down) and the order of the wkv gather were not read; open, with low weight.

Forecast: deadlock.

## The check

~~~text
tile_stack_beit_dsv2_gptneo.py: 47 modules, 1739 lines
E   concourse.bass_interp.DeadlockException: Deadlock detected!
Core 5 deadlocked waiting for Sem101 (pe), sem=115 is_ge 124 in I-4021
Core 5 deadlocked waiting for Sem111 (ring1), sem=16 is_ge 32 in I-1933
Core 5 deadlocked waiting for Sem101 (pe), sem=115 is_ge 116 in I-1954
Core 5 deadlocked waiting for Sem103 (dve), sem=146 is_ge 149 in I-1997
Core 5 deadlocked waiting for Sem101 (pe), sem=115 is_ge 125 in I-4071
(cores stuck: [0, 1, 2, 3, 4, 5, 6, 7]; every core's waits and its program are in check.log)
1 failed
~~~

## Finding the cause

The check answered that all eight cores stop, with ring1 at 16 against 32, and pe and dve waits behind it. Both sides are in lines already read: experts.py waits for dsv2.wu2, and no load range holds it. Does extending the range in dsv2_entry to dsv2.wu2 let the run end?

The message names Sem111 (ring1) at 16, waiting for 32. In src/common/order.py the change puts dsv2.wu2 at number 25, between dsv2.wu0 (24) and dsv2.wg1 (26). The new key 2 in half of src/dsv2/experts.py makes PE wait for ring[25 % 24] at 16 * (25 // 24 + 1) = 32. beit.x1, number 1, gave the 16. The load itself is never issued: the call in dsv2_entry of src/dsv2/stages.py still ends at dsv2.wu0, and the one in dsv2_up starts at dsv2.wg1. The change renamed the ends of other ranges but left this one. PE stops before the j = 2 up product, and the listed pe and dve waits are likely those that stand behind it.

~~~diff
--- a/src/dsv2/stages.py
+++ b/src/dsv2/stages.py
@@ -15,7 +15,7 @@
         done = {}
         with tc.tile_critical(name="dsv2_entry", done=done):
             nc.sync.wait_ge(s.pe, 3)
-            k.load(done, "gptneo.k0", "dsv2.wu0")
+            k.load(done, "gptneo.k0", "dsv2.wu2")
             at = latents.norm(nc, arena, c, t, s)
             query.piece(nc, arena, t, 0)
             query.piece(nc, arena, t, 1)
~~~

The load of dsv2.wu2 is issued in dsv2_entry after dsv2.wu0; its wait for ring[1] at 16 is met by beit.x1, and ring[1] then reaches 32. PE should pass j = 2 and the check likely passes, although the raw and act overlaps named above were not fully read.

~~~text
tile_stack_beit_dsv2_gptneo.py: 47 modules, 1739 lines
Relative error of output 0 in the simulator: 3.510e-03
Relative error of output 1 in the simulator: 5.940e-03
Relative error of output 2 in the simulator: 6.601e-03
1 passed
~~~

## Why

The change puts dsv2.wu2 into ORDER in src/common/order.py as number 25, between dsv2.wu0 and dsv2.wg1, and makes the tensor engine wait for it in half of src/dsv2/experts.py. The load range in dsv2_entry of src/dsv2/stages.py still ended at dsv2.wu0, and the one in dsv2_up began at dsv2.wg1, so the load was not issued. The printed waits of core 5 show ring1 at 16, the amount beit.x1 gives, against 32, and all eight cores were stuck. Extending the dsv2_entry range to dsv2.wu2 was the sole edit, and the check then passed, which bears the cause out. In these runs, a ring wait for a load outside every issued range of ORDER hung the cores, and the versions whose ranges covered every awaited load passed.

Read before the verdict: src/common/stream.py:1-25, src/beit/stages.py:1-80, src/dsv2/plan.py:1-60, src/beit/plan.py:1-60, src/dsv2/stages.py:1-80, src/dsv2/experts.py:1-60, src/dsv2/weights.py:1-70, src/beit/loads.py:1-30.
